# Will this change to a Trainium2 kernel pass its check?

The kernel runs 3 model parts in a row (w2v, aftf, olmo1) on the 8 cores of one Trainium2 chip. It is written with Tile and Bass and kept as a source tree under src/, which a build step joins into one file. The check builds it, runs it in the instruction-level simulator with the race detector on, and compares the outputs with a reference. The source before the change passes.

## The change

~~~diff
--- a/src/schedule.py
+++ b/src/schedule.py
@@ -38,7 +38,6 @@
         load.cast(K, 16, 39)
         near.weigh(K)
         qkv.run(K, 0)
-        near.flip(K)
         load.residual(K)
         qkv.run(K, 1, load.second(K) + aftf_load.early(K))
         aftf_load.vectors(K)
@@ -73,8 +72,9 @@
         project.columns(K, B)
         x1()
         gather(K, "hB_d", "hB_s")
+        near.flip(K)
         fold = olmo1_fold.Fold(K, 0)
-        olmo1_fold.steps(K, fold, 5)
+        olmo1_fold.steps(K, fold, 4)
         warm.run(K, 40)
         mix.run(K, aftf_load.late(K))
         scatter(K, "mix2_d", "mix2_s")
@@ -92,12 +92,12 @@
         mlp.run(K, B, (3,), (0, 1))
     fold = olmo1_fold.Fold(K, 1)
     with exchange.round_of(K, 5, "p2_0_d0", "p2_0_d1", "z3_d", "pB_d0", "pB_d1"):
+        olmo1_fold.steps(K, fold, 4)
         mlp.run(K, C, range(4), range(4), loads=olmo1_load.gate_up(K, "gate10") + olmo1_load.down(K, "dn00", "dn01"))
         scatter(K, "p2_0_d0", "p2_0_s0")
-        olmo1_fold.steps(K, fold, 9)
         mlp.run(K, C, downs=range(4, 8))
         scatter(K, "p2_0_d1", "p2_0_s1")
-        mlp.run(K, B, downs=(2, 3, 4))
+        mlp.run(K, B, downs=(2, 3, 4), beside=fold, every=2)
         finish.run(K, C, ("stg2", 2))
         olmo1_enter.run(K, a["y2"])
         mlp.run(K, B, downs=(5, 6))
@@ -106,8 +106,8 @@
         mlp.run(K, B, downs=(7,))
         mlp.run(K, D, range(4))
         down.residual(K)
-        olmo1_fold.steps(K, fold, 8)
-        mlp.run(K, D, downs=range(8))
+        olmo1_fold.steps(K, fold, 6)
+        mlp.run(K, D, downs=range(8), beside=fold, every=2)
         z3()
         scatter(K, "pB_d0", "pB_s0")
         scatter(K, "pB_d1", "pB_s1")
@@ -116,21 +116,21 @@
     with exchange.round_of(K, 12, "p2_1_d0", "p2_1_d1", "y0_root", "y1_root", *names):
         scatter(K, "p2_1_d0", "p2_1_s0")
         scatter(K, "p2_1_d1", "p2_1_s1")
-        gateup.quarter(K, 0)
-        gateup.quarter(K, 1)
+        for q in range(4):
+            gateup.quarter(K, q)
+        for c in range(2):
+            down.part(K, c)
+            scatter(K, f"p3_d{c}", f"p3_s{c}")
         finish.run(K, B)
         stores.send_stripes(K, a["y0_root"], w2v.B.stripes, a["yB"])
-        gateup.quarter(K, 2)
-        gateup.quarter(K, 3)
+        for c in range(2, 4):
+            down.part(K, c)
+            scatter(K, f"p3_d{c}", f"p3_s{c}")
         finish.run(K, D)
         stores.send_stripes(K, a["y1_root"], ((0, 1), (256, 1)), a["y2"])
-        for c in range(5):
-            if c < 4:
-                down.part(K, c)
-                scatter(K, f"p3_d{c}", f"p3_s{c}")
-            if c:
-                down.total(K, c - 1)
-                stores.send_rows(K, a[f"y2_root{c - 1}"], a[f"y3_{c - 1}"])
+        for c in range(4):
+            down.total(K, c)
+            stores.send_rows(K, a[f"y2_root{c}"], a[f"y3_{c}"])
     stores.store(K, 0, a["y0_root"])
     stores.store(K, 1, a["y1_root"])
     for c in range(4):
--- a/src/w2v/enter.py
+++ b/src/w2v/enter.py
@@ -20,13 +20,15 @@
         full = s.pe.n
         for k in range(8):
             empty(K, s, (s.act, s.dve)[k % 2], a["h0_0"][:, k, :], a.half(k)[:, 0:BLOCK], k, (s.pe, full))
+        for e in (s.act, s.dve):
+            s.free((e, e.n), a["h0_0"])
         s.dve.wait(ready)
         s.pe.wait(s.dve.tick(norms.normalize(nc, a["xe1"][:, :], a["xe1"][:, :], sc)))
         row_columns(K, s)
         s.last(s.pe, a["ident"], a["xe1"], *(a[f"xt{t}"] for t in range(TILES)))
         s.last(s.pool, st, a["power"])
         for e in (s.act, s.dve):
-            s.last(e, a["h0_0"], a["h0_s"], a["vec1"], st, *a.pair)
+            s.last(e, a["h0_s"], a["vec1"], st, *a.pair)
 def stats(K, s, t):
     return norms.stats(s, K.nc, K.A[f"xt{t}"], K.A["st1"][:, t, :])
 def std(K, s, t0, t1, ready):
~~~

## Review

Nothing has been printed yet beyond the change itself, which moves near.flip, fold steps, down.part and the release of h0_0. This read of src/schedule.py is to find out what stands around each moved line and which rounds enclose them.

~~~text
$ cat -n src/schedule.py | sed -n '1,80p'
1	from src.aftf import enter, mix, near
2	from src.aftf import groups as aftf_groups
3	from src.aftf import load as aftf_load
4	from src.aftf import plan as aftf_plan
5	from src.common import arena, consts, exchange, finish, mlp, project, stores, warm
6	from src.common.context import Kernel
7	from src.olmo1 import down, gateup
8	from src.olmo1 import enter as olmo1_enter
9	from src.olmo1 import fold as olmo1_fold
10	from src.olmo1 import load as olmo1_load
11	from src.olmo1 import plan as olmo1_plan
12	from src.w2v import attend, load, qkv
13	from src.w2v import enter as w2v_enter
14	from src.w2v import config as w2v
15	from src.w2v import plan as w2v_plan
16	from src.w2v.groups import GROUP
17	PLAN = {**consts.PLAN, **w2v_plan.PLAN, **aftf_plan.PLAN, **olmo1_plan.PLAN}
18	def run(tc, ins, outs):
19	    nc = tc.nc
20	    with nc.sbuf_tensor("arena", [128, arena.SIZE // 4], arena.F32) as slab:
21	        K = Kernel(tc, ins, outs, arena.Arena(nc, slab, PLAN))
22	        with tc.manual_schedule():
23	            stages(K)
24	def stages(K):
25	    a, load_ = K.A, K.stream.issue
26	    A, B, (C, D), P = GROUP["A"], GROUP["B"], aftf_groups.STRIPES, aftf_groups.PROJECT
27	    load_(K, "first", load.first(K))
28	    K.read_rank()
29	    load.norm_vectors(K)
30	    consts.make(K)
31	    load_(K, "heads", load.entered(K) + load.heads(K) + aftf_load.positions(K) + load.kept(K))
32	    load.other_vectors(K)
33	    with exchange.round_of(K, 6, "h0_1", "mixA_d", "mixB_d", "hA_d", "pA_d0", "pA_d1"):
34	        load.cast(K, 0, 16)
35	        w2v_enter.run(K)
36	        gather(K, "h0_1", "h0_s")
37	        load.biases(K)
38	        load.cast(K, 16, 39)
39	        near.weigh(K)
40	        qkv.run(K, 0)
41	        near.flip(K)
42	        load.residual(K)
43	        qkv.run(K, 1, load.second(K) + aftf_load.early(K))
44	        aftf_load.vectors(K)
45	        olmo1_load.vectors(K)
46	        aftf_load.biases(K)
47	        both = attend.Attend(K, (w2v.A, w2v.B))
48	        attend.steps(K, both, 12)
49	        scatter(K, "mixA_d", "mixA_s")
50	        olmo1_load.cast(K)
51	        attend.steps(K, both, 4)
52	        project.matmuls(K, A)
53	        project.norm(K, A)
54	        project.columns(K, A)
55	        gather(K, "hA_d", "hA_s")
56	        attend.steps(K, both, 4)
57	        mlp.run(K, A, range(4), loads=olmo1_load.gate_up(K, "up00", "up01", "gate00", "gate01"))
58	        mlp.run(K, A, downs=range(4))
59	        scatter(K, "pA_d0", "pA_s0")
60	        mlp.run(K, A, downs=range(4, 8))
61	        pA = scatter(K, "pA_d1", "pA_s1", later=True)
62	        attend.steps(K, both, 5)
63	        pA()
64	        scatter(K, "mixB_d", "mixB_s")
65	        aftf_load.cast(K)
66	    with exchange.round_of(K, 6, "x1_d", "hB_d", "mix2_d", "h2_d0", "h2_d1", "y0_root"):
67	        finish.run(K, A, ("stg2", 0))
68	        enter.run(K, a["yA"])
69	        project.matmuls(K, B)
70	        project.columns(K, aftf_groups.ENTER)
71	        x1 = gather(K, "x1_d", "x1_s", later=True)
72	        project.norm(K, B)
73	        project.columns(K, B)
74	        x1()
75	        gather(K, "hB_d", "hB_s")
76	        fold = olmo1_fold.Fold(K, 0)
77	        olmo1_fold.steps(K, fold, 5)
78	        warm.run(K, 40)
79	        mix.run(K, aftf_load.late(K))
80	        scatter(K, "mix2_d", "mix2_s")
~~~

The lines showed near.flip at line 41 before load.residual, and the new place after gather hB_d at line 75. This read is to find out the rest of src/schedule.py, from line 80 on: the rounds that follow and the final stores.

~~~text
$ cat -n src/schedule.py | sed -n '80,159p'
80	        scatter(K, "mix2_d", "mix2_s")
81	        olmo1_fold.steps(K, fold, 8)
82	        mlp.run(K, B, (0, 1))
83	        project.matmuls(K, P)
84	        project.norm(K, P)
85	        mlp.run(K, B, (2,))
86	        for p in (C, D):
87	            project.columns(K, p)
88	            gather(K, p.hd, p.h)
89	        stores.send_stripes(K, a["y0_root"], w2v.A.stripes, a["yA"])
90	        olmo1_fold.steps(K, fold, 4)
91	        load_(K, "olmo1_1", olmo1_load.gate_up(K, "up10", "up11", "gate11"))
92	        mlp.run(K, B, (3,), (0, 1))
93	    fold = olmo1_fold.Fold(K, 1)
94	    with exchange.round_of(K, 5, "p2_0_d0", "p2_0_d1", "z3_d", "pB_d0", "pB_d1"):
95	        mlp.run(K, C, range(4), range(4), loads=olmo1_load.gate_up(K, "gate10") + olmo1_load.down(K, "dn00", "dn01"))
96	        scatter(K, "p2_0_d0", "p2_0_s0")
97	        olmo1_fold.steps(K, fold, 9)
98	        mlp.run(K, C, downs=range(4, 8))
99	        scatter(K, "p2_0_d1", "p2_0_s1")
100	        mlp.run(K, B, downs=(2, 3, 4))
101	        finish.run(K, C, ("stg2", 2))
102	        olmo1_enter.run(K, a["y2"])
103	        mlp.run(K, B, downs=(5, 6))
104	        olmo1_enter.columns(K)
105	        z3 = gather(K, "z3_d", "z3_s", later=True)
106	        mlp.run(K, B, downs=(7,))
107	        mlp.run(K, D, range(4))
108	        down.residual(K)
109	        olmo1_fold.steps(K, fold, 8)
110	        mlp.run(K, D, downs=range(8))
111	        z3()
112	        scatter(K, "pB_d0", "pB_s0")
113	        scatter(K, "pB_d1", "pB_s1")
114	    load_(K, "olmo1_2", olmo1_load.down(K, "dn10", "dn11"))
115	    names = [f"p3_d{c}" for c in range(4)] + [f"y2_root{c}" for c in range(4)]
116	    with exchange.round_of(K, 12, "p2_1_d0", "p2_1_d1", "y0_root", "y1_root", *names):
117	        scatter(K, "p2_1_d0", "p2_1_s0")
118	        scatter(K, "p2_1_d1", "p2_1_s1")
119	        gateup.quarter(K, 0)
120	        gateup.quarter(K, 1)
121	        finish.run(K, B)
122	        stores.send_stripes(K, a["y0_root"], w2v.B.stripes, a["yB"])
123	        gateup.quarter(K, 2)
124	        gateup.quarter(K, 3)
125	        finish.run(K, D)
126	        stores.send_stripes(K, a["y1_root"], ((0, 1), (256, 1)), a["y2"])
127	        for c in range(5):
128	            if c < 4:
129	                down.part(K, c)
130	                scatter(K, f"p3_d{c}", f"p3_s{c}")
131	            if c:
132	                down.total(K, c - 1)
133	                stores.send_rows(K, a[f"y2_root{c - 1}"], a[f"y3_{c - 1}"])
134	    stores.store(K, 0, a["y0_root"])
135	    stores.store(K, 1, a["y1_root"])
136	    for c in range(4):
137	        stores.store(K, 2, a[f"y2_root{c}"], 512 * c)
138	def gather(K, dst, src, later=False):
139	    return exchange.gather(K, K.A[dst][:, :, :], K.A[src][:, :, :], later)
140	def scatter(K, dst, src, later=False):
141	    return exchange.scatter(K, K.A[dst][:, :, :], K.A[src][:, :, :], later)
~~~

The top of src/schedule.py showed near.weigh at line 39 and near.flip at line 41. This read of src/aftf/near.py is to find out which tiles and PSUM banks near.flip touches and which waits it takes.

~~~text
$ cat -n src/aftf/near.py | sed -n '1,80p'
1	from src.common.section import section
2	from src.common.types import ACTF, ALU, AX
3	def columns(r):
4	    start = (0, 512, 896, 1152)[r]
5	    return slice(start, start + 512 - 128 * r)
6	def weigh(K):
7	    nc, a = K.nc, K.A
8	    pos, m = a["pos"], a["negmax"]
9	    with section(K, "near") as s:
10	        for t in range(4):
11	            s.act.wait(s.dve.tick(nc.vector.tensor_reduce(out=m[:, t : t + 1], in_=pos[:, t, :], axis=AX.X, op=ALU.max, negate=True)))
12	            ready = s.act.tick(nc.scalar.activation(out=pos[:, t, :], in_=pos[:, t, :], func=ACTF.Exp, bias=m[:, t : t + 1], scale=1.0))
13	            diag = pos[:, t, 128 * t : 128 * t + 128]
14	            s.pool.wait(ready)
15	            s.pool.tick(nc.gpsimd.affine_select(out=diag, in_=diag, pattern=[[-1, 128]], compare_op=ALU.is_ge, fill=0.0, base=0, channel_multiplier=1))
16	        s.last(s.act, m)
17	        s.last(s.pool, pos)
18	def flip(K):
19	    nc, a = K.nc, K.A
20	    pos, nearT = a["pos"], a["nearT"]
21	    with section(K, "near_flip") as s:
22	        emptied = []
23	        for r in range(4):
24	            ps = a.half(6 + r % 2)
25	            s.pe.wait(*emptied[r - 2 : r - 1])
26	            for t in range(r, 4):
27	                step = nc.tensor.transpose(ps[:, 128 * t : 128 * t + 128], pos[:, t, 128 * r : 128 * r + 128], a["ident"][:, :])
28	            s.dve.wait(s.pe.tick(step))
29	            emptied.append(s.dve.tick(nc.vector.tensor_copy(nearT[:, columns(r)], ps[:, 128 * r : 512])))
30	        s.last(s.pe, pos, a["ident"])
31	        s.last(s.dve, nearT, a.pair[3])
~~~

schedule.py showed fold steps called with counts 5, 8, 4 and then 9, 8 before the change. This read of src/olmo1/fold.py is to find out how many steps a fold holds and what happens when some remain or too many are asked.

~~~text
$ cat -n src/olmo1/fold.py | sed -n '1,31p'
1	from src.common.section import section
2	from src.common.types import ALU
3	class Fold:
4	    def __init__(self, K, c):
5	        self.K, self.c, self.i, self.scaled, self.added = K, c, 0, [], []
6	        self.todo = [(w, k) for w in ("up", "gate") for k in range(8)]
7	    def into(self, s, _):
8	        self.s = s
9	    def step(self):
10	        if self.i < len(self.todo):
11	            self.scaled.append(self.scale(*self.todo[self.i]))
12	        if 0 < self.i <= len(self.todo):
13	            self.add(*self.todo[self.i - 1])
14	        self.i += 1
15	    def scale(self, w, k):
16	        s, a, nc = self.s, self.K.A, self.K.nc
17	        high, g, t = a[f"{w}{self.c}1"], a["vec3"], a[f"ft{self.c}{self.i % 3}"]
18	        s.last(s.dve, high, g, t)
19	        s.dve.wait(*self.added[-2:-1])
20	        return s.dve.tick(nc.vector.tensor_scalar(out=t[:, :], in0=high[:, k, :], scalar1=g[:, 8 + k : 9 + k], scalar2=None, op0=ALU.mult))
21	    def add(self, w, k):
22	        s, a, nc = self.s, self.K.A, self.K.nc
23	        low, g, t = a[f"{w}{self.c}0"], a["vec3"], a[f"ft{self.c}{(self.i - 1) % 3}"]
24	        s.dve.wait(self.scaled[self.i - 1])
25	        s.last(s.dve, low, g, t)
26	        self.added.append(s.dve.tick(nc.vector.scalar_tensor_tensor(out=low[:, k, :], in0=low[:, k, :], scalar=g[:, k : k + 1], in1=t[:, :], op0=ALU.mult, op1=ALU.add)))
27	def steps(K, fold, n):
28	    with section(K, f"fold{fold.c}{fold.i}") as s:
29	        fold.into(s, None)
30	        for _ in range(n):
31	            fold.step()
~~~

The change passes beside=fold and every=2 to mlp.run, which schedule.py lines 100 and 110 do not pass today. This read of src/common/mlp.py is to find out whether these arguments exist and where the steps fall.

~~~text
$ cat -n src/common/mlp.py | sed -n '1,58p'
1	from src.common.section import section
2	from src.common.types import ACTF
3	def chunks(T):
4	    n = 8 if 8 * T <= 512 else 4
5	    return [(r, n) for r in range(0, 8, n)]
6	class Banks:
7	    def __init__(self, K, s):
8	        self.K, self.s, self.i, self.emptied = K, s, 0, []
9	    def take(self, n):
10	        self.s.pe.wait(*self.emptied[-2:-1] if self.i > 1 else ())
11	        self.i += 1
12	        return self.K.A.bank(6 + (self.i - 1) % 2)[:, 0:n]
13	    def give(self, mark):
14	        self.emptied.append(mark)
15	        return mark
16	def up(K, s, p, banks, tiles):
17	    nc, a, T = K.nc, K.A, p.T
18	    h, w, hid = a[p.hd], a[p.wup], a[p.hid]
19	    for j in tiles:
20	        for r0, nr in chunks(T):
21	            ps = banks.take(nr * T)
22	            for k in range(8):
23	                cols = h[:, r0 : r0 + nr, T * k : T * k + T]
24	                mm = nc.tensor.matmul(ps, lhsT=w[:, k, 128 * j : 128 * j + 128], rhs=cols, start=k == 0, stop=k == 7)
25	            s.act.wait(s.pe.tick(mm))
26	            b, out = a[p.vec][:, p.bup + j : p.bup + j + 1], hid[:, j, r0 * T : r0 * T + nr * T]
27	            s.last(s.pe, h, w)
28	            s.last(s.act, hid, a[p.vec], a.pair[3])
29	            banks.give(s.act.tick(nc.scalar.activation(out=out, in_=ps, func=ACTF.Gelu_apprx_tanh, bias=b)))
30	            yield
31	def down(K, s, p, banks, tiles):
32	    nc, a, T = K.nc, K.A, p.T
33	    w, hid = a[p.wdn], a[p.hid]
34	    s.pe.wait(*banks.emptied[-1:])
35	    for j in tiles:
36	        for r0, nr in chunks(T):
37	            ps = banks.take(nr * T)
38	            for k in range(4):
39	                mm = nc.tensor.matmul(ps, lhsT=w[:, k, 128 * j : 128 * j + 128], rhs=hid[:, k, r0 * T : r0 * T + nr * T], start=k == 0, stop=k == 3)
40	            e, copy = ((s.dve, nc.vector.tensor_copy), (s.act, nc.scalar.copy))[banks.i % 2]
41	            e.wait(s.pe.tick(mm))
42	            out = a[f"{p.ps}{j // 4}"]
43	            s.last(s.pe, w, hid)
44	            s.last(e, out, a.pair[3])
45	            banks.give(e.tick(copy(out[:, r0 : r0 + nr, T * (j % 4) : T * (j % 4) + T], ps.rearrange("p (s t) -> p s t", t=T))))
46	            yield
47	def run(K, p, ups=(), downs=(), beside=None, loads=(), every=1):
48	    a = K.A
49	    with section(K, f"mlp_{p.hid}_{len(ups)}{len(downs)}") as s:
50	        banks = Banks(K, s)
51	        if beside:
52	            beside.into(s, (4,))
53	        for steps in (up(K, s, p, banks, ups), down(K, s, p, banks, downs)):
54	            for _ in steps:
55	                if banks.i == 1:
56	                    K.stream.put(K, s, loads, (s.pe, 1))
57	                if beside and banks.i % every == 0:
58	                    beside.step()
~~~

near.flip at near.py lines 18 to 31 reads pos and ident and writes nearT. This read of src/aftf/plan.py is to find out where pos, nearT and negmax lie.

~~~text
$ cat -n src/aftf/plan.py | sed -n '1,37p'
1	from src.common.types import BF16, F32
2	KB = 1024
3	PLAN = {
4	    "pos": (42 * KB, (128, 4, 512), BF16, 0, 9),
5	    "nearT": (156 * KB + 256, (128, 1280), BF16, 0, 10),
6	    "wq2": (22 * KB, (128, 8, 128), BF16, 0, 10),
7	    "wk2": (24 * KB, (128, 8, 128), BF16, 0, 10),
8	    "wv2": (20 * KB, (128, 8, 128), BF16, 0, 10),
9	    "wup2": (26 * KB, (128, 8, 512), BF16, 0, 14),
10	    "wdn2": (34 * KB, (128, 4, 1024), BF16, 0, 14),
11	    "wo2": (70 * KB, (128, 8, 1024), BF16, 8, 12),
12	    "x1_s": (123 * KB + 512, (128, 8, 64), BF16, 8, 10),
13	    "x1_d": (135 * KB, (128, 8, 512), BF16, 7, 10),
14	    "heT": (62 * KB, (128, 512), BF16, 10, 10),
15	    "hvT": (63 * KB, (128, 512), BF16, 10, 10),
16	    "sig": (64 * KB, (128, 512), BF16, 10, 10),
17	    "heN": (65 * KB, (128, 4, 128), BF16, 10, 10),
18	    "hvN": (66 * KB, (128, 4, 128), BF16, 10, 10),
19	    "rden": (114 * KB, (128, 512), F32, 10, 10),
20	    "mix2_s": (119 * KB, (128, 8, 64), BF16, 10, 12),
21	    "mix2_d": (120 * KB, (128, 8, 64), BF16, 10, 12),
22	    "xC": (110 * KB, (64, 1024), F32, 8, 15),
23	    "zg2": (205 * KB, (64, 1024), BF16, 8, 15),
24	    **{f"h2_s{h}": (124 * KB + 512 + 512 * h, (128, 8, 32), BF16, 12, 14) for h in range(2)},
25	    **{f"h2_d{h}": ((127 + 4 * h) * KB, (128, 8, 256), BF16, 10, 14) for h in range(2)},
26	    **{f"hid2_{h}": ((155 + 2 * h) * KB, (128, 4, 256), BF16, 14, 14) for h in range(2)},
27	    **{f"p2_{h}_s{j}": ((165 + 8 * h + 2 * j) * KB, (128, 8, 128), BF16, 14, 15) for h in range(2) for j in range(2)},
28	    **{f"p2_{h}_d{j}": ((169 + 8 * h + 2 * j) * KB, (128, 8, 128), BF16, 10, 15) for h in range(2) for j in range(2)},
29	    "y2": (42 * KB, (64, 1024), BF16, 15, 17),
30	    "bo2": (199 * KB, (64, 1024), BF16, 5, 8),
31	    "bd2": (201 * KB, (64, 1024), BF16, 5, 15),
32	    "vec2": (197 * KB + 160, (128, 40), F32, 0, 15),
33	    "vec2_b": (198 * KB, (128, 40), BF16, 0, 7),
34	    "stg2": (197 * KB + 512, (128, 3, 16), F32, 4, 15),
35	    "negmax": (198 * KB + 512, (128, 8), F32, 0, 10),
36	    "bkrow": (198 * KB + 128, (1, 128), BF16, 0, 10),
37	}
~~~

This read of src/w2v/plan.py is to find out where h0_0 and the other first-layer tiles lie.

~~~text
$ cat -n src/w2v/plan.py | sed -n '1,53p'
1	from src.common.types import BF16, F32
2	KB = 1024
3	PLAN = {
4	    **{f"xt{t}": ((46 + 2 * t) * KB, (128, 1024), BF16, 0, 0) for t in range(5)},
5	    "xe1": (56 * KB, (80, 1024), BF16, 0, 0),
6	    "h0_s": (58 * KB, (128, 8, 80), BF16, 0, 1),
7	    "h0_0": (0, (128, 8, 640), BF16, 0, 1),
8	    "h0_1": (10 * KB, (128, 8, 640), BF16, 0, 1),
9	    "wq1": (121 * KB, (128, 8, 128), BF16, 0, 1),
10	    "wk1": (123 * KB, (128, 8, 128), BF16, 0, 1),
11	    "wv1": (125 * KB, (128, 8, 128), BF16, 0, 1),
12	    "vT": (190 * KB, (128, 640), BF16, 1, 1),
13	    "qA": (135 * KB, (128, 512), BF16, 1, 6),
14	    "qB": (136 * KB, (128, 768), BF16, 1, 6),
15	    "kT": (137 * KB + 512, (128, 1280), BF16, 1, 6),
16	    "v": (140 * KB, (128, 10, 128), BF16, 1, 6),
17	    "p0": (142 * KB + 512, (128, 640), BF16, 2, 6),
18	    "p1": (142 * KB + 1792, (128, 640), BF16, 2, 6),
19	    "p2": (142 * KB + 3072, (128, 640), BF16, 2, 6),
20	    "p3": (142 * KB + 4352, (128, 640), BF16, 2, 6),
21	    **{f"pT{i}": ((181 * KB, 147 * KB + 512)[i // 2] + 4480 * (i % 2), (128, 5, 448), BF16, 2, 6) for i in range(4)},
22	    "wo1": (70 * KB, (128, 8, 1024), BF16, 0, 7),
23	    "wup1": (86 * KB, (128, 8, 512), BF16, 0, 9),
24	    "wdn1": (94 * KB, (128, 4, 1024), BF16, 0, 11),
25	    "xA": (102 * KB, (64, 1024), F32, 0, 8),
26	    "xB": (106 * KB, (96, 1024), F32, 0, 13),
27	    "xAb": (110 * KB, (64, 1024), BF16, 0, 1),
28	    "xBb": (112 * KB, (96, 1024), BF16, 0, 1),
29	    "mixA_s": (114 * KB, (128, 8, 64), BF16, 2, 4),
30	    "mixA_d": (115 * KB, (128, 8, 64), BF16, 0, 4),
31	    "mixB_s": (116 * KB, (128, 8, 96), BF16, 3, 7),
32	    "mixB_d": (117 * KB + 512, (128, 8, 96), BF16, 0, 7),
33	    "hA_s": (121 * KB, (128, 8, 64), BF16, 4, 6),
34	    "hB_s": (122 * KB, (128, 8, 96), BF16, 7, 9),
35	    "hA_d": (127 * KB, (128, 8, 512), BF16, 0, 6),
36	    "hB_d": (143 * KB, (128, 8, 768), BF16, 7, 9),
37	    "hidA": (159 * KB, (128, 4, 512), BF16, 6, 6),
38	    "hidB": (159 * KB, (128, 4, 768), BF16, 9, 11),
39	    **{f"pA_s{h}": (165 * KB + 4096 * h, (128, 8, 256), BF16, 6, 8) for h in range(2)},
40	    **{f"pA_d{h}": (173 * KB + 4096 * h, (128, 8, 256), BF16, 0, 8) for h in range(2)},
41	    **{f"pB_s{h}": (181 * KB + 6144 * h, (128, 8, 384), BF16, 11, 13) for h in range(2)},
42	    **{f"pB_d{h}": (143 * KB + 6144 * h, (128, 8, 384), BF16, 11, 13) for h in range(2)},
43	    "yA": (193 * KB, (64, 1024), BF16, 8, 10),
44	    "yB": (195 * KB, (96, 1024), BF16, 13, 14),
45	    "vec1_b": (199 * KB, (128, 40), BF16, 0, 1),
46	    "vec1": (197 * KB, (128, 40), F32, 0, 13),
47	    "bo1": (66 * KB, (96, 1024), BF16, 0, 1),
48	    "bd1": (68 * KB, (96, 1024), BF16, 0, 13),
49	    "st1": (62 * KB + 512, (128, 6, 16), F32, 0, 1),
50	    "stg1": (197 * KB + 768, (128, 2, 16), F32, 4, 13),
51	    "att1": (63 * KB, (128, 20, 4), F32, 2, 6),
52	    "zg": (64 * KB, (96, 1024), BF16, 4, 7),
53	}
~~~

fold.py lines 6 and 10 to 14 make 16 items, so the last add runs on step 17; schedule.py lines 77, 81, 90 gave 5+8+4 = 17 and the change gives 4+8+4 = 16 (fold 0, hazard one). Other hazards: order of down.part, total, finish; pos and nearT for flip; the two h0_0 marks. Which tiles and banks does down.py use?

~~~text
$ cat -n src/olmo1/down.py | sed -n '1,42p'
1	from src.common.section import section
2	def part(K, ch):
3	    nc, a = K.nc, K.A
4	    out = a[f"p3_s{ch}"]
5	    with section(K, f"down_olmo1_{ch}") as s:
6	        for half, (clock, copy) in enumerate(((s.dve, nc.vector.tensor_copy), (s.act, nc.scalar.copy))):
7	            ps = a.bank(2 * half + ch % 2)
8	            for n in range(2):
9	                cols = slice(512 * ch + 128 * (2 * half + n), 512 * ch + 128 * (2 * half + n) + 128)
10	                for j in range(8):
11	                    dn, hid = a[f"dn{j // 4}{j // 2 % 2}"], a[f"hid3_s{j // 2}"]
12	                    step = nc.tensor.matmul(ps[:, 256 * n : 256 * n + 256], lhsT=dn[:, j % 2, cols], rhs=hid[:, j % 2, :], start=j == 0, stop=j == 7)
13	                    s.last(s.pe, dn, hid)
14	            clock.wait(s.pe.tick(step))
15	            dst = out[:, :, 64 * half : 64 * half + 64].rearrange("p s (n t) -> p n s t", n=2)
16	            s.free(clock.tick(copy(dst, ps.rearrange("p (n s t) -> p n s t", n=2, s=8))), out, a.pair[half])
17	def residual(K):
18	    nc, a = K.nc, K.A
19	    ps = a.half(6)[:, 0:256]
20	    with section(K, "residual_olmo1") as s:
21	        for n in range(8):
22	            step = nc.tensor.transpose(ps[:, 32 * n : 32 * n + 32], a["y2"][0:32, 128 * n : 128 * n + 128], a["ident"][0:32, 0:32])
23	        s.act.wait(s.pe.tick(step))
24	        s.act.tick(nc.scalar.copy(a["y1T"][:, :], ps))
25	        s.last(s.pe, a["y2"], a["ident"])
26	        s.last(s.act, a["y1T"], a.pair[3])
27	def total(K, ch):
28	    nc, a = K.nc, K.A
29	    parts, res, yT, y, ident = a[f"p3_d{ch}"], a["y1T"], a[f"y3T{ch}"], a[f"y3_{ch}"], a["ident"]
30	    with section(K, f"total_olmo1_{ch}") as s:
31	        ps, rows = a.bank(4)[:, 0:128], a.half(6)[0:32, 0:512]
32	        nc.tensor.matmul(ps, lhsT=ident[:, :], rhs=res[:, 128 * (ch % 2) : 128 * (ch % 2) + 128], start=True, stop=False)
33	        for r in range(8):
34	            step = nc.tensor.matmul(ps, lhsT=ident[:, :], rhs=parts[:, r, :], start=False, stop=r == 7)
35	        s.dve.wait(s.pe.tick(step))
36	        s.pe.wait(s.dve.tick(nc.vector.tensor_copy(yT[:, :], ps)))
37	        for n in range(4):
38	            step = nc.tensor.transpose(rows[:, 128 * n : 128 * n + 128], yT[:, 32 * n : 32 * n + 32], ident[:, :])
39	        s.dve.wait(s.pe.tick(step))
40	        s.dve.tick(nc.vector.tensor_copy(y[:, :], rows))
41	        s.last(s.pe, parts, res, ident, yT)
42	        s.last(s.dve, y, a.pair[2], a.pair[3])
~~~

For Fold(K, 0), fold.py line 26 writes the result into the low tile up00 or gate00. This read of src/olmo1/gateup.py is to find out which quarter reads gate00 chunk 7.

~~~text
$ cat -n src/olmo1/gateup.py | sed -n '1,26p'
1	from src.common.section import section
2	from src.common.types import ACTF, ALU
3	def quarter(K, q, loads=()):
4	    nc, a = K.nc, K.A
5	    z, hid = a["z3_d"], a[f"hid3_s{q}"]
6	    half = q // 2
7	    with section(K, f"gateup{q}") as s:
8	        for j in range(2):
9	            ps, sg = a.pair[j], a[f"sg{j}"]
10	            for i, w in enumerate(("gate", "up")):
11	                for c in range(8):
12	                    piece = a[f"{w}{half}0"]
13	                    lhsT = piece[:, c, :].rearrange("p (m j) -> p m j", j=4)[:, :, 2 * (q % 2) + j]
14	                    s.last(s.pe, piece)
15	                    step = nc.tensor.matmul(ps[:, i, 0:256], lhsT=lhsT, rhs=z[:, :, 32 * c : 32 * c + 32], start=c == 0, stop=c == 7)
16	                full = s.pe.tick(step)
17	                if s.pe.n == 1:
18	                    K.stream.put(K, s, loads, full)
19	                if i == 0:
20	                    s.act.wait(full)
21	                    ready = s.act.tick(nc.scalar.activation(out=sg[:, :], in_=ps[:, 0, 0:256], func=ACTF.Silu))
22	            s.dve.wait(full, ready)
23	            done = s.dve.tick(nc.vector.tensor_tensor(out=hid[:, j, :], in0=sg[:, :], in1=ps[:, 1, 0:256], op=ALU.mult))
24	            s.free(done, a.pair[j], sg)
25	        s.last(s.pe, z)
26	        s.last(s.dve, hid)
~~~

The files read so far name fold only in schedule.py, fold.py and the beside argument of mlp.py. This grep over all of src/ is to find out every place where a Fold is made or stepped, so that the count of steps is complete.

~~~text
$ grep -rnE 'fold|beside|\.step\(|\.into\(' src
src/olmo1/fold.py:27:def steps(K, fold, n):
src/olmo1/fold.py:28:    with section(K, f"fold{fold.c}{fold.i}") as s:
src/olmo1/fold.py:29:        fold.into(s, None)
src/olmo1/fold.py:31:            fold.step()
src/schedule.py:9:from src.olmo1 import fold as olmo1_fold
src/schedule.py:76:        fold = olmo1_fold.Fold(K, 0)
src/schedule.py:77:        olmo1_fold.steps(K, fold, 5)
src/schedule.py:81:        olmo1_fold.steps(K, fold, 8)
src/schedule.py:90:        olmo1_fold.steps(K, fold, 4)
src/schedule.py:93:    fold = olmo1_fold.Fold(K, 1)
src/schedule.py:97:        olmo1_fold.steps(K, fold, 9)
src/schedule.py:109:        olmo1_fold.steps(K, fold, 8)
src/common/stream.py:21:def folded(K, name, src, k=8):
src/common/mlp.py:47:def run(K, p, ups=(), downs=(), beside=None, loads=(), every=1):
src/common/mlp.py:51:        if beside:
src/common/mlp.py:52:            beside.into(s, (4,))
src/common/mlp.py:57:                if beside and banks.i % every == 0:
src/common/mlp.py:58:                    beside.step()
src/aftf/load.py:2:from src.common.stream import blocked, folded
src/aftf/load.py:19:        *(folded(K, f"w{n}2", "aftf_w_" + n) for n in "kvq"),
src/aftf/load.py:20:        folded(K, "wup2", "aftf_w_mup"),
src/w2v/attend.py:98:        attend.into(s, (4, 6))
src/w2v/attend.py:100:            attend.step()
src/w2v/load.py:2:from src.common.stream import blocked, folded
src/w2v/load.py:20:    return [folded(K, f"w{n}1", "w2v_w_" + n) for n in "vkq"]
src/w2v/load.py:22:    return [blocked(K, "wo1", "w2v_w_o"), folded(K, "wup1", "w2v_w_up"), blocked(K, "wdn1", "w2v_w_down")]
~~~

The grep over src/ for fold showed Fold(K, 0) at schedule.py line 76 stepped at lines 77, 81 and 90, and Fold(K, 1) from line 93. near.py lines 18 to 31 read pos and write nearT, and the new place lies after the first round. This grep over src/ is to find out every reader and writer of pos, nearT and h0_0, and so whether anything reads nearT before line 75 of schedule.py.

~~~text
$ grep -rnE '"nearT"|"pos"|"h0_0"|"negmax"' src
src/aftf/mix.py:25:        step = nc.tensor.matmul(K.A.bank(bank)[:, 128 * r : 512], lhsT=src[:, r, :], rhs=K.A["nearT"][:, columns(r)], start=r == 0, stop=r == 3, skip_group_check=True)
src/aftf/mix.py:29:    vec, m = a["vec2"], a["negmax"]
src/aftf/mix.py:55:        s.last(s.pe, a["x1_d"], a["wk2"], a["wv2"], a["wq2"], a["bkrow"], a["ones"], a["ident"], a["nearT"])
src/aftf/near.py:8:    pos, m = a["pos"], a["negmax"]
src/aftf/near.py:20:    pos, nearT = a["pos"], a["nearT"]
src/aftf/plan.py:4:    "pos": (42 * KB, (128, 4, 512), BF16, 0, 9),
src/aftf/plan.py:5:    "nearT": (156 * KB + 256, (128, 1280), BF16, 0, 10),
src/aftf/plan.py:35:    "negmax": (198 * KB + 512, (128, 8), F32, 0, 10),
src/aftf/load.py:16:    return [blocked(K, "pos", "aftf_pos")]
src/w2v/plan.py:7:    "h0_0": (0, (128, 8, 640), BF16, 0, 1),
src/w2v/enter.py:22:            empty(K, s, (s.act, s.dve)[k % 2], a["h0_0"][:, k, :], a.half(k)[:, 0:BLOCK], k, (s.pe, full))
src/w2v/enter.py:29:            s.last(e, a["h0_0"], a["h0_s"], a["vec1"], st, *a.pair)
~~~

mlp.py lines 3 to 5 make one or two chunks per column block depending on T, which sets the count of fold 1 steps. This grep over src/ is to find out T for groups B, C and D.

~~~text
$ grep -rnE 'T=|at=|pd=|x=|hd=|Group|STRIPES|namedtuple' src
src/olmo1/down.py:12:                    step = nc.tensor.matmul(ps[:, 256 * n : 256 * n + 256], lhsT=dn[:, j % 2, cols], rhs=hid[:, j % 2, :], start=j == 0, stop=j == 7)
src/olmo1/down.py:32:        nc.tensor.matmul(ps, lhsT=ident[:, :], rhs=res[:, 128 * (ch % 2) : 128 * (ch % 2) + 128], start=True, stop=False)
src/olmo1/down.py:34:            step = nc.tensor.matmul(ps, lhsT=ident[:, :], rhs=parts[:, r, :], start=False, stop=r == 7)
src/olmo1/gateup.py:15:                    step = nc.tensor.matmul(ps[:, i, 0:256], lhsT=lhsT, rhs=z[:, :, 32 * c : 32 * c + 32], start=c == 0, stop=c == 7)
src/schedule.py:26:    A, B, (C, D), P = GROUP["A"], GROUP["B"], aftf_groups.STRIPES, aftf_groups.PROJECT
src/common/warm.py:6:            step = K.nc.tensor.matmul(K.A.bank(7)[:, 0:128], lhsT=ident[:, :], rhs=ident[:, :], start=True, stop=True)
src/common/mlp.py:24:                mm = nc.tensor.matmul(ps, lhsT=w[:, k, 128 * j : 128 * j + 128], rhs=cols, start=k == 0, stop=k == 7)
src/common/mlp.py:39:                mm = nc.tensor.matmul(ps, lhsT=w[:, k, 128 * j : 128 * j + 128], rhs=hid[:, k, r0 * T : r0 * T + nr * T], start=k == 0, stop=k == 3)
src/common/project.py:11:                mm = nc.tensor.matmul(a.bank(2 * half)[0:T, :], lhsT=mix[:, r, :], rhs=w[:, r, cols], start=r == 0, stop=r == 7)
src/common/finish.py:12:                    mm = nc.tensor.matmul(ps[rows, 128 * j : 128 * j + 128], lhsT=pd[:, r, T * j : T * j + T], rhs=a["ident"][:, :], start=r == 0, stop=r == 7)
src/common/exchange.py:23:    return send(K, dst, flat, later, repeat="R p c -> S p R c")
src/aftf/mix.py:10:        nc.tensor.matmul(ps, lhsT=bias_row, rhs=a["ones"][:, :], start=True, stop=False)
src/aftf/mix.py:12:        step = nc.tensor.matmul(ps, lhsT=a[w][:, k, :], rhs=x[:, k], start=k == 0 and bias_row is None, stop=k == 7)
src/aftf/mix.py:25:        step = nc.tensor.matmul(K.A.bank(bank)[:, 128 * r : 512], lhsT=src[:, r, :], rhs=K.A["nearT"][:, columns(r)], start=r == 0, stop=r == 3, skip_group_check=True)
src/aftf/config.py:1:D, HID, TOKENS, STRIPES, MINE = 1024, 4096, 512, 2, 64
src/aftf/groups.py:3:ENTER = SimpleNamespace(T=MINE, at=0, z="zg2", h="x1_s", vec="vec2", gain=GA, bias=BA, banks=(4, 5))
src/aftf/groups.py:4:PROJECT = SimpleNamespace(T=MINE, mix="mix2_d", w="wo2", x="xC", z="zg2", scratch="stg2", row=1, eps=EPS, after="bd2")
src/aftf/groups.py:7:        T=32, at=32 * h, z="zg2", h=f"h2_s{h}", vec="vec2", gain=GM, bias=BM, banks=((4, 5), (0, 2))[h], hd=f"h2_d{h}", wup="wup2", hid=f"hid2_{h}", bup=BUP,
src/aftf/groups.py:8:        wdn="wdn2", ps=f"p2_{h}_s", pd=f"p2_{h}_d", x="xC", y="y2",
src/aftf/groups.py:10:STRIPES = (stripe(0), stripe(1))
src/w2v/config.py:7:class Group:
src/w2v/config.py:17:A = Group("A", ((1, 2), (513, 2)), ((0, 320), (320, 192)))
src/w2v/config.py:18:B = Group("B", ((0, 2), (512, 2), (1024, 1)), ((0, 320), (320, 448)))
src/w2v/groups.py:7:        T=g.mine, mix=f"mix{n}_d", w="wo1", x="x" + n, z="zg", h=f"h{n}_s", scratch="stg1", row="AB".index(n), vec="vec1", gain=GM, bias=BM, eps=EPS,
src/w2v/groups.py:8:        after="bd1", banks=banks, hd=f"h{n}_d", wup="wup1", hid="hid" + n, bup=BUP, wdn="wdn1", ps=f"p{n}_s", pd=f"p{n}_d", y="y" + n, at=0,
src/w2v/attend.py:49:            step = nc.tensor.matmul(out, lhsT=q[rows, cols], rhs=kT[rows, c : c + 320], start=True, stop=True)
src/w2v/attend.py:89:            step = nc.tensor.matmul(out[rows, :], lhsT=a["v"][:, 5 * b + r, rows], rhs=pT[:, r, 0:n], start=r == 0, stop=r == 4)
src/w2v/qkv.py:31:            step = nc.tensor.matmul(ps[:, half, 0:n], lhsT=a[w][:, k, :], rhs=parts(K, b, k)[half], start=k == 0, stop=k == 7)
~~~

mix.py line 25 reads nearT and no src line reads it before; D has T=32. No line gave the error limit. With one fold 0 step missing and that limit unknown, does the changed kernel give wrong values?

## Verdict

1. The change moves near.flip, folds, parts and totals, and frees h0_0 early.
2. Fold 0, the largest risk: fold.py line 6 makes 2 x 8 = 16 items, and lines 10 to 14 add item i-1 on step i, so 17 steps are needed. schedule.py lines 77, 81, 90 gave 5+8+4 = 17; now 4+8+4 = 16. The grep over src/ and the change show no other step. The add of (gate, 7) is lost: gate00 chunk 7 keeps raw low rows without gain or high rows. gateup.py lines 11 to 15 read it in quarters 0 and 1, hence hid3_s0 and hid3_s1, then p3 and y3.
3. Fold 1: 4 + 3 (B: 3 blocks x 2 chunks, every second) + 6 + 4 (D: 8 blocks x 1 chunk) = 17, complete.
4. Flip: pos lasts to stage 9, nearT is first read at mix.py line 25, after flip.
5. h0_0: marks follow the eight writes, on act and dve.
6. Last round: the order is alike on each core. Entry-barrier code was not read: open, likely harmless.
7. The error limit was not printed: open, but one eighth of half the gate is likely visible.

Forecast: wrong values.

## The check

~~~text
tile_stack_w2v_aftf_olmo1.py: 37 modules, 1227 lines
Relative error of output 0 in the simulator: 3.564e-03
Relative error of output 1 in the simulator: 4.761e-03
Relative error of output 2 in the simulator: 6.158e-02
E   AssertionError: relative error 6.157615e-02 > 2e-2 in output 2
E   assert 0.061576146681012696 < 0.02
1 failed
~~~

## Finding the cause

The run showed wrong values: output 2 has relative error 6.157615e-02 against the limit 2e-2, while outputs 0 and 1 stay at 3.564e-03 and 4.761e-03. This patch gives fold 0 its seventeenth step back. Does output 2 return under the limit while the rest of the change stays?

The assertion names output 2, the olmo1 output built from y2_root, with relative error 6.157615e-02 > 2e-2; outputs 0 and 1 are within it. In src/olmo1/fold.py, line 6 lists 16 items and lines 10 to 14 scale item i and add item i-1, so a fold needs 17 steps. The change cut the first fold 0 call in src/schedule.py from 5 to 4, and the later calls stay at 8 and 4: 4+8+4 = 16. Steps 1 to 16 add items 0 to 14, so the add of item 15, (gate, 7), never runs. gate00 chunk 7 keeps its unscaled low rows and lacks the high rows. src/olmo1/gateup.py lines 11 to 15 multiply it in quarters 0 and 1.

~~~diff
--- a/src/schedule.py
+++ b/src/schedule.py
@@ -74,7 +74,7 @@
         gather(K, "hB_d", "hB_s")
         near.flip(K)
         fold = olmo1_fold.Fold(K, 0)
-        olmo1_fold.steps(K, fold, 4)
+        olmo1_fold.steps(K, fold, 5)
         warm.run(K, 40)
         mix.run(K, aftf_load.late(K))
         scatter(K, "mix2_d", "mix2_s")
~~~

With 5+8+4 = 17 steps the add of (gate, 7) runs, gate00 is fully folded, and output 2 likely falls below 2e-2. Outputs 0 and 1 likely keep 3.564e-03 and 4.761e-03, and the check likely passes.

~~~text
tile_stack_w2v_aftf_olmo1.py: 37 modules, 1227 lines
Relative error of output 0 in the simulator: 3.564e-03
Relative error of output 1 in the simulator: 4.761e-03
Relative error of output 2 in the simulator: 5.818e-03
1 passed
~~~

## Why

In src/olmo1/fold.py a fold has 16 items. Each step scales the next item, while one is left, and adds the item scaled the step before, so the last add falls on step 17. The change cut the first call for Fold(K, 0) in src/schedule.py from 5 steps to 4, leaving 4+8+4 = 16. The add of (gate, 7) never ran, so chunk 7 of gate00 stayed unfolded when src/olmo1/gateup.py multiplied it in quarters 0 and 1. Output 2 had relative error 6.157615e-02 against the limit 2e-2. Restoring 5 steps, the patch's one edit, brought it to 5.818e-03, and the check passed; outputs 0 and 1 read the same in both runs.

In these runs output 2 failed with 16 steps for fold 0 and passed with 17, counted over all its calls.

Read before the verdict: src/schedule.py:1-80, src/schedule.py:80-159, src/aftf/near.py:1-80, src/olmo1/fold.py:1-31, src/common/mlp.py:1-58, src/aftf/plan.py:1-37, src/w2v/plan.py:1-53, src/olmo1/down.py:1-42, src/olmo1/gateup.py:1-26.
